# Will this change to a Trainium2 kernel pass its check?

The kernel runs 3 model parts in a row (internvit, dcn, santa) on the 8 cores of one Trainium2 chip. It is written with Tile and Bass and kept as a source tree under src/, which a build step joins into one file. The check builds it, runs it in the instruction-level simulator with the race detector on, and compares the outputs with a reference. The source before the change passes.

## The change

~~~diff
--- a/src/internvit/enter.py
+++ b/src/internvit/enter.py
@@ -19,15 +19,19 @@
         turn.block(4)
         turn.block(5)
         xa = [turn.out[i] for i in range(2, 4)]
-        keys = proj.heads(1, 0, pp[1][:, 0, :], xa)
-        proj.spread(1, 0, pp[1][:, 0, :], keys, lambda: proj.inverses([pp[2][:, i, :] for i in range(2)], pp[1][:, 1, :]))
+        kbank, qbank = pp[1][:, 0, :], pp[1][:, 1, :]
+        proj.heads(1, 0, kbank, xa)
         turn.block(6)
         turn.block(7)
         xb = [turn.out[i] for i in range(4, 8)]
+        proj.inverses([pp[2][:, i, :] for i in range(2)], qbank)
+        proj.close(1, 0, kbank)
         f.pe.wait(proj.columns)
-        proj.spread(0, 0, pp[1][:, 1, :], proj.heads(0, 0, pp[1][:, 1, :], xa))
+        proj.heads(0, 0, qbank, xa)
+        proj.close(0, 0, qbank)
         f.pe.wait(proj.done[1, 0, 1])
-        proj.spread(1, 1, pp[1][:, 0, :], proj.heads(1, 1, pp[1][:, 0, :], xb))
+        proj.heads(1, 1, kbank, xb)
+        proj.close(1, 1, kbank)
         turned = k.late.turn(f, turn.out[7], pp[3][:, 1, :].bitcast(BF16))
         f.pe.wait(proj.spreadable)
         proj.values(0, vbank[0], xa, 0)
@@ -38,7 +42,8 @@
         proj.values(1, vbank[1], xb, 1)
         att.max_unit(f, 0, 2)
         f.pe.wait(proj.done[0, 0, 1])
-        proj.spread(0, 1, pp[1][:, 1, :], proj.heads(0, 1, pp[1][:, 1, :], xb))
+        proj.heads(0, 1, qbank, xb)
+        proj.close(0, 1, qbank)
         att.max_unit(f, 0, 3)
         projected = att.projected(f)
         f.pe.wait(proj.done["v", 1], proj.done["v", 0])
--- a/src/internvit/ln1.py
+++ b/src/internvit/ln1.py
@@ -12,32 +12,34 @@
         v.loaded.append(f.load(f.sp, k.sems.x[i], v.xs[i][:], x[256 * i : 256 * i + 256, :].rearrange("(p t) c -> p t c", t=2)))
         f.finish(v.loaded[i], v.xs[i])
     quarter(0)
-    for i, n in enumerate(("g_a", "b_a")):
-        f.load(f.sp, k.sems.early, v.gb[:, i, :], ins[cfg.N + n].rearrange("(p j) -> p j", p=P))
-    for b, n in enumerate("qkv"):
-        e = f.load(f.sp, k.sems.early, v.brow[0:1, b, :], ins[cfg.N + "b_" + n].rearrange("(o c) -> o c", o=1))
-    k.spid = k.nc.sync.partition_id()
-    xl = f.load(f.sp, k.sems.own[0], v.xl[:], x[bass.ds(k.spid * P, P), :])
     for b, n in enumerate("qkv"):
         f.finish(f.load(f.sp, k.sems.w[b], v.wraw[:, b], ins[cfg.N + "w_" + n].rearrange("(p j) c -> p j c", p=P)), v.wraw)
     for i in range(1, 4):
         quarter(i)
+    xl = f.load(f.act, k.sems.own[0], v.xl[:], x[bass.ds(k.nc.scalar.partition_id() * P, P), :])
+    for i, n in enumerate(("g_a", "b_a")):
+        f.load(f.act, k.sems.early, v.gb[:, i, :], ins[cfg.N + n].rearrange("(p j) -> p j", p=P))
+    for b, n in enumerate("qkv"):
+        e = f.load(f.act, k.sems.early, v.brow[0:1, b, :], ins[cfg.N + "b_" + n].rearrange("(o c) -> o c", o=1))
+    k.nc.scalar.preload_act_table_set(LOG_EXP)
     f.finish(k.late.load(f, f.act, k.sems.late), v.pk1)
     return xl, e
+def padding(k, v):
+    with k.flows.section("vit_padding") as f:
+        f.finish(f.dve.tick(k.nc.vector.memset(v.srall[:], 0.0)), v.srall)
+        f.finish(f.dve.tick(k.nc.vector.memset(v.lift[:], 0.0)), v.lift)
 def statistics(k, v):
     nc, c, pp = k.nc, k.c, k.arena.pp
     with k.flows.section("vit_statistics") as f:
-        nc.scalar.preload_act_table_set(LOG_EXP)
         xl, e = start_loads(k, f, v)
         fixed_parts(k, f, v)
-        warm(k, pp[1][:, 0, :], 24)
-        m = f.dve.tick(nc.vector.memset(v.bsel[:], 0.0))
-        f.dve.wait(m, e)
-        nc.vector.tensor_copy(v.gain[:], v.gb[:, 0, :])
-        m = f.dve.tick(nc.vector.tensor_copy(v.bsel[:, :, 3:6], v.gb[:, 1, :].unsqueeze(2).broadcast_to([P, cfg.KB, 3])))
-        f.finish(m, v.bsel, v.gain, v.gb, v.brow)
+        warm(k, pp[1][:, 0, :], 18)
+        bm = f.dve.tick(nc.vector.memset(v.bsel[:], 0.0))
         f.dve.wait(statistics_of(k, f, v.st6, v.xl, 2, xl))
         m = aggregate(k, f, [v.mr[:, 0:2]], [v.st6[:]])
+        f.dve.wait(bm, e)
+        nc.vector.tensor_copy(v.gain[:], v.gb[:, 0, :])
+        f.finish(f.dve.tick(nc.vector.tensor_copy(v.bsel[:, :, 3:6], v.gb[:, 1, :].unsqueeze(2).broadcast_to([P, cfg.KB, 3]))), v.bsel, v.gain, v.gb, v.brow)
         f.act.wait(m)
         m = f.act.tick(nc.scalar.activation(v.lnv[:], v.mr[:, 1:2], ACT.Ln, bias=c.eps6[:]))
         f.act.wait(m)
@@ -60,6 +62,7 @@
         m = f.dve.tick(nc.vector.tensor_copy(v.sr[0:ROWS, :], out))
         f.finish(m, v.sr, v.mr, v.t9, v.lnv, v.xl, v.st6, c.eps6, pp[2])
         f.finish(t, c.ident, c.ones, pp[1])
+        k.spid = k.nc.sync.partition_id()
         for b, pair in ((0, pp[0]), (1, pp[3])):
             f.finish(turn.out[b], v.xnT, pair)
 def fixed_parts(k, f, v):
--- a/src/internvit/qkv.py
+++ b/src/internvit/qkv.py
@@ -5,7 +5,7 @@
 class Project:
     def __init__(self, k, f, v):
         self.k, self.f, self.v, self.done = k, f, v, {}
-        rows = v.srall[0:ROWS].rearrange("p r c -> p (r c)")
+        rows = v.srall[:].rearrange("p r c -> p (r c)")
         self.halves = [rows[:, cfg.HALF * h : cfg.HALF * (h + 1)].rearrange("p (n t) -> p t n", t=2) for h in range(2)]
     def rows(self, half, b):
         return self.halves[half][:, b // 2, P * (b % 2) : P * (b % 2) + P]
@@ -34,25 +34,25 @@
     def inverses(self, banks, columns):
         f, v, nc, c = self.f, self.v, self.k.nc, self.k.c
         for half in range(2):
-            m = f.pe.tick(nc.tensor.matmul(banks[half], c.invs[0:ROWS, :], self.halves[half], start=True, stop=True))
+            m = f.pe.tick(nc.tensor.matmul(banks[half], c.invs[:], self.halves[half], start=True, stop=True))
             f.act.wait(m)
             self.spreadable = f.act.tick(nc.scalar.copy(v.rsb[:, half, :], banks[half]))
         for b in range(8):
-            ins = nc.tensor.matmul(columns[:, b : b + 1], self.rows(b // 4, b % 4), c.inv[0:ROWS, :], start=True, stop=True)
+            ins = nc.tensor.matmul(columns[:, b : b + 1], self.rows(b // 4, b % 4), c.inv[:], start=True, stop=True)
         m = f.pe.tick(ins)
         f.dve.wait(m)
         self.columns = f.dve.tick(nc.vector.tensor_copy(v.rscol[:], columns[:, 0:8]))
     def heads(self, i, half, bank, xt):
         f, v, nc = self.f, self.v, self.k.nc
         s = slice(half * cfg.HALF, (half + 1) * cfg.HALF)
-        f.pe.wait(self.scaled, *xt, self.const)
-        terms = [(v.ws[:, i, j, :], v.xnT[:, j, s]) for j in range(cfg.KB)]
-        return f.pe.tick(accumulate(self.k, bank, terms + [(v.lift[0:ROWS, P * i : P * (i + 1)], self.halves[half])]))
-    def spread(self, i, half, bank, m, before=None):
+        f.pe.wait(self.scaled, *xt)
+        for j in range(cfg.KB):
+            nc.tensor.matmul(bank, v.ws[:, i, j, :], v.xnT[:, j, s], start=j == 0, stop=False)
+    def close(self, i, half, bank):
         f, v, nc = self.f, self.v, self.k.nc
-        if before:
-            before()
         s = slice(half * cfg.HALF, (half + 1) * cfg.HALF)
+        f.pe.wait(self.const)
+        m = f.pe.tick(nc.tensor.matmul(bank, v.lift[:, P * i : P * (i + 1)], self.halves[half], start=False, stop=True))
         f.dve.wait(m, self.spreadable)
         for h in range(cfg.HEADS):
             a = slice(64 * h, 64 * h + 64)
@@ -64,7 +64,7 @@
         for b in (2 * part, 2 * part + 1):
             p = half * 4 + b
             terms = [(v.xnT[:, j, p * P : (p + 1) * P], v.ws[:, 2, j, :]) for j in range(cfg.KB)]
-            ins = accumulate(self.k, bank[:, b, :], terms + [(self.rows(half, b), v.lift[0:ROWS, 2 * P :])])
+            ins = accumulate(self.k, bank[:, b, :], terms + [(self.rows(half, b), v.lift[:, 2 * P :])])
         m = f.pe.tick(ins)
         if part:
             f.dve.wait(m, self.columns)
--- a/src/schedule.py
+++ b/src/schedule.py
@@ -12,6 +12,7 @@
     v, m, d, s = setup(k)
     pp, tiles = k.arena.pp, arrivals(v, m, d, s)
     att = Attend(k, v, (pp[0], pp[3]), [pp[2][:, i, :] for i in range(2)], [pp[1][:, i, :] for i in range(2)])
+    ln1.padding(k, v)
     with k.x.line(len(tiles), [t[:] for t in tiles]) as line:
         internvit(k, line, v, m, d, s, att)
         dcn(k, line, m, d, s)
~~~

## Review

The diff adds ln1.padding(k, v) to src/schedule.py and widens the row operands to all partitions. What stands around that call, and in which order do the sections run?

~~~text
$ cat -n src/schedule.py | sed -n '1,70p'
1	from src.common.types import P
2	from src.dcn import cross0, cross1, finish, weights
3	from src.internvit import enter, half_b, ln1
4	from src.internvit import mlp as vmlp
5	from src.internvit.attend import Attend
6	from src.outputs import store
7	from src.santa import config as santa
8	from src.santa import mlp as smlp
9	from src.santa.down import reduce
10	from src.setup import arrivals, setup
11	def run(k):
12	    v, m, d, s = setup(k)
13	    pp, tiles = k.arena.pp, arrivals(v, m, d, s)
14	    att = Attend(k, v, (pp[0], pp[3]), [pp[2][:, i, :] for i in range(2)], [pp[1][:, i, :] for i in range(2)])
15	    with k.x.line(len(tiles), [t[:] for t in tiles]) as line:
16	        internvit(k, line, v, m, d, s, att)
17	        dcn(k, line, m, d, s)
18	        tokens(k, line, m, d, s)
19	def internvit(k, line, v, m, d, s, att):
20	    ln1.statistics(k, v)
21	    line.gather(v.srall[0 : ln1.ROWS], v.sr[0 : ln1.ROWS], "R p c -> S p R c")
22	    enter.run(k, v, att)
23	    enter.to_owners(line, v.mixa, v.gotA)
24	    half_b.run(k, v, m, att)
25	    line.to_sibling(m.hA[:, 1], m.hA[:, 0])
26	    enter.to_owners(line, v.mixb, v.gotB)
27	    vmlp.first(k, v, m)
28	    line.to_sibling(m.hB[:, 1], m.hB[:, 0])
29	    line.to_sibling(m.gA[:], m.sA[:])
30	    vmlp.total(k, m, "A")
31	    line.gather(d.yT, m.y0A, "R p k j -> S p R k j")
32	    vmlp.second_up(k, m, lambda f: weights.load_rows(k, f, d, (s.bd, santa.N + "b_down")), lambda f: weights.fold(k, f), d.flag)
33	    line.meet(d.flags, d.flag)
34	def dcn(k, line, m, d, s):
35	    cross0.run(k, d)
36	    for x1all, x1h, d2got, d2p in ((d.x1allA, d.x1hA, d.d2gotA, d.d2pA), (d.x1allB, d.x1hB, d.d2gotB, d.d2pB)):
37	        line.gather(x1all, x1h, "R p m c -> S p R m c")
38	        line.swap(d2got, d2p, "R p s c -> s p R c")
39	    cross1.run(k, d)
40	    for stall, st, h2all, h2 in ((d.stallA, d.stA, d.h2allA, d.h2A), (d.stallB, d.stB, d.h2allB, d.h2B)):
41	        line.gather(stall, st, "R p b c -> S p R b c")
42	        line.gather(h2all, h2, "R p c -> S p R c")
43	    finish.run(k, d, m, s)
44	    line.gather(s.st3all, d.st3, "R p b c -> S p R b c")
45	    line.gather(s.yall, d.y1T, "R p m t -> S p R m t")
46	    for every, half in ((s.every1a, 0), (s.every1b, 1)):
47	        line.to_first(lambda r: every[:, r], d.y1[:, 2 * half : 2 * half + 2], every)
48	def tokens(k, line, m, d, s):
49	    smlp.run_up(k, s, m)
50	    store(k, s, "0a")
51	    store(k, s, "1")
52	    line.to_sibling(m.gB[:], m.sB[:])
53	    vmlp.total(k, m, "B")
54	    smlp.run_down(k, s, m)
55	    line.swap(s.got0, s.part0, "R p s t -> s p R t")
56	    line.to_first(lambda r: s.every0[:, r], m.y0r[:], s.every0)
57	    line.swap(s.got1, s.part1, "R p s t -> s p R t")
58	    store(k, s, "0b")
59	    for i in range(2):
60	        reduce(k, s, d, i)
61	        for every, n, y2 in ((s.every2a[i], P, s.y2a[i]), (s.every2b[i], 64, s.y2b[i])):
62	            line.to_first(lambda r: every[0:n, r], y2[0:n], every, own=False)
63	    store(k, s, "2.0")
64	    store(k, s, "2.1")
~~~

The added call would stand between lines 14 and 15, before the line is opened, and line 21 gathers v.srall[0 : ln1.ROWS] after statistics. From the diff's hunks of src/internvit/ln1.py: which instructions wait on what, and who writes bsel, brow and xl?

~~~text
$ cat -n src/internvit/ln1.py | sed -n '1,80p'
1	import concourse.bass as bass
2	from src.internvit import config as cfg
3	from src.common.norm import aggregate
4	from src.common.norm import statistics as statistics_of
5	from src.common.pe import warm
6	from src.common.types import ACT, LOG_EXP, P
7	ROWS = 9
8	DVE_COPIES = (3, 5)
9	def start_loads(k, f, v):
10	    ins, x, v.loaded = k.ins, k.ins[cfg.N + "x"], []
11	    def quarter(i):
12	        v.loaded.append(f.load(f.sp, k.sems.x[i], v.xs[i][:], x[256 * i : 256 * i + 256, :].rearrange("(p t) c -> p t c", t=2)))
13	        f.finish(v.loaded[i], v.xs[i])
14	    quarter(0)
15	    for i, n in enumerate(("g_a", "b_a")):
16	        f.load(f.sp, k.sems.early, v.gb[:, i, :], ins[cfg.N + n].rearrange("(p j) -> p j", p=P))
17	    for b, n in enumerate("qkv"):
18	        e = f.load(f.sp, k.sems.early, v.brow[0:1, b, :], ins[cfg.N + "b_" + n].rearrange("(o c) -> o c", o=1))
19	    k.spid = k.nc.sync.partition_id()
20	    xl = f.load(f.sp, k.sems.own[0], v.xl[:], x[bass.ds(k.spid * P, P), :])
21	    for b, n in enumerate("qkv"):
22	        f.finish(f.load(f.sp, k.sems.w[b], v.wraw[:, b], ins[cfg.N + "w_" + n].rearrange("(p j) c -> p j c", p=P)), v.wraw)
23	    for i in range(1, 4):
24	        quarter(i)
25	    f.finish(k.late.load(f, f.act, k.sems.late), v.pk1)
26	    return xl, e
27	def statistics(k, v):
28	    nc, c, pp = k.nc, k.c, k.arena.pp
29	    with k.flows.section("vit_statistics") as f:
30	        nc.scalar.preload_act_table_set(LOG_EXP)
31	        xl, e = start_loads(k, f, v)
32	        fixed_parts(k, f, v)
33	        warm(k, pp[1][:, 0, :], 24)
34	        m = f.dve.tick(nc.vector.memset(v.bsel[:], 0.0))
35	        f.dve.wait(m, e)
36	        nc.vector.tensor_copy(v.gain[:], v.gb[:, 0, :])
37	        m = f.dve.tick(nc.vector.tensor_copy(v.bsel[:, :, 3:6], v.gb[:, 1, :].unsqueeze(2).broadcast_to([P, cfg.KB, 3])))
38	        f.finish(m, v.bsel, v.gain, v.gb, v.brow)
39	        f.dve.wait(statistics_of(k, f, v.st6, v.xl, 2, xl))
40	        m = aggregate(k, f, [v.mr[:, 0:2]], [v.st6[:]])
41	        f.act.wait(m)
42	        m = f.act.tick(nc.scalar.activation(v.lnv[:], v.mr[:, 1:2], ACT.Ln, bias=c.eps6[:]))
43	        f.act.wait(m)
44	        nc.scalar.activation(v.mr[:, 1:2], v.lnv[:], ACT.Exp, scale=0.5)
45	        m = f.act.tick(nc.scalar.activation(v.mr[:, 2:3], v.lnv[:], ACT.Exp, scale=-0.5))
46	        f.dve.wait(m)
47	        m = f.dve.tick(nc.vector.tensor_copy(v.t9[:, :, 0], v.mr[:]))
48	        nc.vector.tensor_copy(v.t9[:, :, 2], v.mr[:])
49	        f.dve.wait(m)
50	        m = f.dve.tick(nc.vector.tensor_sub(v.t9[:, :, 1], v.mr[:], v.t9[:, :, 0]))
51	        turn = Turn(k, f, v)
52	        f.pe.wait(v.loaded[0])
53	        turn.block(0)
54	        turn.block(1)
55	        warm(k, pp[1][:, 0, :], 16)
56	        f.pe.wait(m)
57	        out = pp[2][0:ROWS, 0, 0:P]
58	        t = f.pe.tick(nc.tensor.matmul(out, v.t9[:].rearrange("p a b -> p (a b)"), c.ident[:], start=True, stop=True))
59	        f.dve.wait(t)
60	        m = f.dve.tick(nc.vector.tensor_copy(v.sr[0:ROWS, :], out))
61	        f.finish(m, v.sr, v.mr, v.t9, v.lnv, v.xl, v.st6, c.eps6, pp[2])
62	        f.finish(t, c.ident, c.ones, pp[1])
63	        for b, pair in ((0, pp[0]), (1, pp[3])):
64	            f.finish(turn.out[b], v.xnT, pair)
65	def fixed_parts(k, f, v):
66	    parts = ((v.va[:, 0, :, 64:128], 1.0, ()), (v.va[:, 1, :, 0:64], 1.0, (v.va,)), (v.mneg[:], 0.0, (v.mneg,)))
67	    parts += ((v.ka[64:128, :, :], 0.0, ()), (v.qa[64:128, :, :], 0.0, (v.qa,)), (v.ka[64:65, :, :], 1.0, (v.ka,)))
68	    for part, value, tensors in parts:
69	        m = f.pool.tick(k.nc.gpsimd.memset(part, value))
70	        f.pool.wait(m)
71	        f.finish(m, *tensors)
72	def own_loads(k, f, v):
73	    for i in range(2):
74	        own = f.load(f.sp, k.sems.own[1], v.xo[64 * i : 64 * i + 64, :], k.ins[cfg.N + "x"][bass.ds(k.spid * cfg.OWN + cfg.HALF * i, cfg.OWN), :])
75	    f.finish(own, v.xo)
76	class Turn:
77	    def __init__(self, k, f, v):
78	        self.k, self.f, self.v = k, f, v
79	        self.banks = [k.arena.pp[i][:].rearrange("p b (k q) -> p (b k) q", k=4) for i in (0, 3)]
80	        self.turned, self.out = {}, {}
~~~

The schedule lines above place the padding call before the line opens; where its tiles lie was not shown there. From the diff's names: where are lift, srall, invs, inv, partition_id and the early semaphore written or read over all of src?

~~~text
$ grep -rnE '\blift\b|srall|\binvs?\b|partition_id|\bspid\b|sems\.(early|own)|\bearly\b' src
src/outputs.py:4:    rows = lambda out, in_: k.nc.sync.dma_start(out=out, in_=in_, cond=k.spid == 0)
src/internvit/plan.py:14:    "srall": ([8, 128], BF16, 63488),
src/internvit/plan.py:21:    "lift": ([384], BF16, 69632),
src/internvit/enter.py:18:        proj.lift()
src/internvit/enter.py:58:        f.finish(projected, v.xnT, v.srall, v.lift, k.c.invs, k.c.inv)
src/internvit/qkv.py:8:        rows = v.srall[0:ROWS].rearrange("p r c -> p (r c)")
src/internvit/qkv.py:23:    def lift(self):
src/internvit/qkv.py:33:        self.const = f.dve.tick(nc.vector.scalar_tensor_tensor(v.lift[0:ROWS, :], v.head[0:ROWS, :], c.turn[0:ROWS, :], v.tail[0:ROWS, :], ALU.mult, ALU.add))
src/internvit/qkv.py:37:            m = f.pe.tick(nc.tensor.matmul(banks[half], c.invs[0:ROWS, :], self.halves[half], start=True, stop=True))
src/internvit/qkv.py:41:            ins = nc.tensor.matmul(columns[:, b : b + 1], self.rows(b // 4, b % 4), c.inv[0:ROWS, :], start=True, stop=True)
src/internvit/qkv.py:50:        return f.pe.tick(accumulate(self.k, bank, terms + [(v.lift[0:ROWS, P * i : P * (i + 1)], self.halves[half])]))
src/internvit/qkv.py:67:            ins = accumulate(self.k, bank[:, b, :], terms + [(self.rows(half, b), v.lift[0:ROWS, 2 * P :])])
src/internvit/ln1.py:16:        f.load(f.sp, k.sems.early, v.gb[:, i, :], ins[cfg.N + n].rearrange("(p j) -> p j", p=P))
src/internvit/ln1.py:18:        e = f.load(f.sp, k.sems.early, v.brow[0:1, b, :], ins[cfg.N + "b_" + n].rearrange("(o c) -> o c", o=1))
src/internvit/ln1.py:19:    k.spid = k.nc.sync.partition_id()
src/internvit/ln1.py:20:    xl = f.load(f.sp, k.sems.own[0], v.xl[:], x[bass.ds(k.spid * P, P), :])
src/internvit/ln1.py:74:        own = f.load(f.sp, k.sems.own[1], v.xo[64 * i : 64 * i + 64, :], k.ins[cfg.N + "x"][bass.ds(k.spid * cfg.OWN + cfg.HALF * i, cfg.OWN), :])
src/schedule.py:21:    line.gather(v.srall[0 : ln1.ROWS], v.sr[0 : ln1.ROWS], "R p c -> S p R c")
src/common/consts.py:11:    "invs": ([P], BF16, 1152),
src/common/consts.py:12:    "inv": ([1], BF16, 1408),
src/common/consts.py:32:        nc.vector.tensor_add(c.invs[:], c.identf[:, 6:7].broadcast_to([P, P]), c.identf[:, 7:8].broadcast_to([P, P]))
src/common/consts.py:33:        nc.vector.tensor_add(c.inv[:], c.identf[:, 6:7], c.identf[:, 7:8])
src/setup.py:14:    k.sems = SimpleNamespace(x=some("x", 4), own=some("own", 2), w=some("w", 3), early=sem("early"), late=sem("late"), tail=sem("tail"))
src/setup.py:29:    k.pid = k.nc.vector.partition_id()
src/setup.py:32:    return [v.srall, v.gotA, v.gotB, *(getattr(m, n + h) for n in "hg" for h in "AB"), d.yT, d.flags, d.x1allA, d.d2gotA, d.x1allB, d.d2gotB, d.stallA, d.stallB, d.h2allA, d.h2allB, s.st3all, s.yall, s.every0, s.every1a, s.every1b, s.got0, s.got1, *s.every2a, *s.every2b]
~~~

In ln1.py, lines 52 to 58 put a transpose matmul on the tensor engine after the waits; brow and bsel are released at line 38. The grep put srall at byte 63488 and lift at 69632 of src/internvit/plan.py, and enter.py line 58 releases both. The hazards are padding zeroing bytes another live tile holds, zeros landing after gathered rows, missing waits, and count mixing on early. Which tiles share those bytes?

~~~text
$ cat -n src/internvit/plan.py | sed -n '1,60p'
1	from src.common.types import BF16, F32
2	ENTER = {
3	    "xnT": ([8, 1024], BF16, 0),
4	    **{f"xs{i}": ([2, 1024], BF16, 16384 + 4096 * i) for i in range(4)},
5	    "rsb": ([2, 512], F32, 32768),
6	    "xl": ([1024], BF16, 36864),
7	    "pT": ([4, 512], BF16, 81920),
8	    "rc": ([512], F32, 86016),
9	    "wraw": ([3, 8, 128], BF16, 79872),
10	    "ws": ([3, 8, 128], BF16, 45056),
11	    "qa": ([2, 1024], BF16, 51200),
12	    "ka": ([2, 1024], BF16, 55296),
13	    "va": ([2, 8, 128], BF16, 59392),
14	    "srall": ([8, 128], BF16, 63488),
15	    "mixa": ([512], BF16, 63488),
16	    "mixb": ([512], BF16, 64512),
17	    "gotA": ([8, 64], BF16, 65536),
18	    "gotB": ([8, 64], BF16, 66560),
19	    "xo": ([1024], BF16, 67584),
20	    "xb": ([8, 128], F32, 69632),
21	    "lift": ([384], BF16, 69632),
22	    "head": ([384], BF16, 70400),
23	    "tail": ([384], F32, 71168),
24	    "sr": ([128], BF16, 72704),
25	    "bsel": ([8, 9], BF16, 72960),
26	    "rscol": ([8], F32, 73120),
27	    "lnv": ([1], F32, 73152),
28	    "t9": ([3, 3], BF16, 73184),
29	    "pk1": ([128], BF16, 73984),
30	    "gain": ([8], F32, 74496),
31	    "gb": ([2, 8], BF16, 74592),
32	    "cols1": ([64], F32, 74656),
33	    "cols1b": ([64], BF16, 74912),
34	    "brow": ([3, 128], BF16, 75168),
35	    "st6": ([2, 6], F32, 76000),
36	    "mr": ([3], F32, 76064),
37	    "mneg": ([2, 4, 72], BF16, 76512),
38	}
39	MLP = {
40	    "hA": ([2, 8, 64], BF16, 79872),
41	    "xhA": ([8, 64], BF16, 49152),
42	    "xhB": ([8, 64], BF16, 82944),
43	    "sqA": ([8, 64], BF16, 50176),
44	    "sqB": ([8, 64], BF16, 84992),
45	    "rsA": ([64], F32, 73728),
46	    "rsB": ([64], F32, 86272),
47	    "x2A": ([8, 64], F32, 40960),
48	    "cA": ([8, 64], F32, 43008),
49	    "x2B": ([8, 64], F32, 45056),
50	    "cB": ([8, 64], F32, 47104),
51	    "sA": ([8, 64], BF16, 49152),
52	    "sB": ([8, 64], BF16, 50176),
53	    "hid": ([16, 128], BF16, 51200),
54	    "y0A": ([8, 64], BF16, 59392),
55	    "y0B": ([8, 64], BF16, 60416),
56	    "y0r": ([512], BF16, 61440),
57	    "hB": ([2, 8, 64], BF16, 67584),
58	    "ob": ([8], F32, 77664),
59	    "db": ([8], F32, 77696),
60	    "gA": ([8, 64], BF16, 77824),
~~~

The plan gives srall 8*128*2 = 2048 bytes from 63488 to 65536, shared with mixa and mixb, and lift 384*2 = 768 bytes from 69632 to 70400, shared with xb. The widened operands also reach invs and inv, which the grep showed at lines 32 and 33 of consts.py. Are their partitions from 9 up written with zeros?

~~~text
$ cat -n src/common/consts.py | sed -n '1,60p'
1	from src.common.arena import CONST_AT, CONST_BYTES
2	from src.common.types import ALU, BF16, F32, P
3	PLACES = {
4	    "identf": ([P], F32, 0),
5	    "ident": ([P], BF16, 512),
6	    "ones": ([P], BF16, 768),
7	    "eps6": ([1], F32, 1024),
8	    "eps5": ([1], F32, 1056),
9	    "neg": ([9], BF16, 1088),
10	    "pos": ([9], BF16, 1120),
11	    "invs": ([P], BF16, 1152),
12	    "inv": ([1], BF16, 1408),
13	    "rest": ([1], F32, 1440),
14	    "turn": ([1], F32, 1472),
15	}
16	def make(k):
17	    c, nc = k.arena.place("const", PLACES, CONST_AT, CONST_BYTES), k.nc
18	    k.c = c
19	    with k.flows.section("consts") as f:
20	        m = f.pool.tick(nc.gpsimd.memset(c.identf[:], 1.0))
21	        f.pool.wait(m)
22	        m = f.pool.tick(nc.gpsimd.affine_select(out=c.identf[:], in_=c.identf[:], compare_op=ALU.is_equal, fill=0.0, base=0, pattern=[[-1, P]], channel_multiplier=1))
23	        f.dve.wait(m)
24	        nc.vector.tensor_copy(c.ident[:], c.identf[:])
25	        nc.vector.memset(c.ones[:], 1.0)
26	        nc.vector.memset(c.eps6[:], 1e-6)
27	        nc.vector.memset(c.eps5[:], 1e-5)
28	        for t, at, value in ((c.neg, 0, -1.0), (c.pos, 3, 1.0)):
29	            m = f.dve.tick(nc.vector.memset(t[:], 0.0))
30	            f.dve.wait(m)
31	            nc.vector.memset(t[:, at : at + 3], value)
32	        nc.vector.tensor_add(c.invs[:], c.identf[:, 6:7].broadcast_to([P, P]), c.identf[:, 7:8].broadcast_to([P, P]))
33	        nc.vector.tensor_add(c.inv[:], c.identf[:, 6:7], c.identf[:, 7:8])
34	        m = f.dve.tick(nc.vector.tensor_add(c.rest[:], c.identf[:, 2:3], c.identf[:, 5:6]))
35	        f.dve.wait(m)
36	        f.dve.tick(nc.vector.tensor_scalar(c.turn[:], c.rest[:], -2.0, 1.0, ALU.mult, ALU.add))
37	        f.end(*(getattr(c, n) for n in PLACES), lanes=("dve",))
~~~

On consts.py lines 22, 32 and 33 invs and inv are sums of identity columns 6 and 7, written on all partitions and zero from partition 9 up, so these widened operands are sound. The diff opens and closes the accumulations separately. In enter.py, in which banks do the reordered groups sit, what waits stand before each reuse, and what is released at the end?

~~~text
$ cat -n src/internvit/enter.py | sed -n '1,75p'
1	from src.internvit.ln1 import Turn, own_loads
2	from src.internvit.qkv import Project
3	from src.common.pe import warm
4	from src.common.types import BF16
5	def to_owners(line, mix, got):
6	    line.swap(got, mix[:].rearrange("p (s q) -> p s q", s=8), "R p s q -> s p R q")
7	def run(k, v, att):
8	    pp = k.arena.pp
9	    with k.flows.section("vit_attention") as f:
10	        own_loads(k, f, v)
11	        k.stream.issue(f, "down3")
12	        turn, proj = Turn(k, f, v), Project(k, f, v)
13	        vbank = [pp[2][:, i, :].rearrange("p (b c) -> p b c", b=4) for i in range(2)]
14	        proj.bias_rows(pp[2][:, 1, :])
15	        proj.scale_weights()
16	        turn.block(2)
17	        turn.block(3)
18	        proj.lift()
19	        turn.block(4)
20	        turn.block(5)
21	        xa = [turn.out[i] for i in range(2, 4)]
22	        keys = proj.heads(1, 0, pp[1][:, 0, :], xa)
23	        proj.spread(1, 0, pp[1][:, 0, :], keys, lambda: proj.inverses([pp[2][:, i, :] for i in range(2)], pp[1][:, 1, :]))
24	        turn.block(6)
25	        turn.block(7)
26	        xb = [turn.out[i] for i in range(4, 8)]
27	        f.pe.wait(proj.columns)
28	        proj.spread(0, 0, pp[1][:, 1, :], proj.heads(0, 0, pp[1][:, 1, :], xa))
29	        f.pe.wait(proj.done[1, 0, 1])
30	        proj.spread(1, 1, pp[1][:, 0, :], proj.heads(1, 1, pp[1][:, 0, :], xb))
31	        turned = k.late.turn(f, turn.out[7], pp[3][:, 1, :].bitcast(BF16))
32	        f.pe.wait(proj.spreadable)
33	        proj.values(0, vbank[0], xa, 0)
34	        att.max_unit(f, 0, 0, [proj.done[1, 0, 0], proj.done[0, 0, 0], proj.done[1, 1, 0], turn.out[6]])
35	        proj.values(0, vbank[0], xa, 1)
36	        att.max_unit(f, 0, 1, [turned])
37	        proj.values(1, vbank[1], xb, 0)
38	        proj.values(1, vbank[1], xb, 1)
39	        att.max_unit(f, 0, 2)
40	        f.pe.wait(proj.done[0, 0, 1])
41	        proj.spread(0, 1, pp[1][:, 1, :], proj.heads(0, 1, pp[1][:, 1, :], xb))
42	        att.max_unit(f, 0, 3)
43	        projected = att.projected(f)
44	        f.pe.wait(proj.done["v", 1], proj.done["v", 0])
45	        warm(k, pp[2][:, 1, :], 22)
46	        att.max_row(f, 0)
47	        warm(k, pp[2][:, 1, :], 6)
48	        att.mixfree = [proj.done[1, 1, 1], proj.done[0, 1, 1]]
49	        f.pe.wait(proj.done[0, 1, 1])
50	        att.stage(f, 0, True)
51	        att.stage(f, 1, True, v.mixa)
52	        att.stage(f, 2, True, v.mixa)
53	        last = att.read[att.blocks - 1]
54	        f.finish(att.mixfree[1], v.mixa, v.rc)
55	        f.finish(att.exps[att.blocks - 1], pp[2])
56	        f.finish(att.row[3], v.qa, pp[0], pp[3])
57	        f.finish(last, pp[1], v.qa, v.ka, v.va, v.pT, k.c.ident)
58	        f.finish(projected, v.xnT, v.srall, v.lift, k.c.invs, k.c.inv)
59	        for mark in (proj.scaled, proj.biased):
60	            f.finish(mark, v.wraw)
61	        f.finish(proj.done[0, 1, 1], v.rsb)
62	        f.finish(proj.done["v", 1], v.rscol)
63	        f.finish(proj.const, v.head, v.tail, k.c.rest, k.c.turn)
64	        f.finish(proj.scaled, v.gain)
65	        f.finish(turned, v.cols1, v.cols1b)
66	        f.finish(att.rowed, v.mneg, v.ws, v.brow, v.bsel, v.pk1, k.c.ones, k.c.neg, k.c.pos)
~~~

The line 58 release of projected for srall, lift, invs and inv was printed by the earlier grep. From the diff's hunks of src/internvit/qkv.py: what do scale, lift, const, spreadable and done wait on, in order, and over which bytes do the lift writers run?

~~~text
$ cat -n src/internvit/qkv.py | sed -n '1,80p'
1	from src.internvit import config as cfg
2	from src.internvit.ln1 import ROWS
3	from src.common.pe import accumulate
4	from src.common.types import ALU, P
5	class Project:
6	    def __init__(self, k, f, v):
7	        self.k, self.f, self.v, self.done = k, f, v, {}
8	        rows = v.srall[0:ROWS].rearrange("p r c -> p (r c)")
9	        self.halves = [rows[:, cfg.HALF * h : cfg.HALF * (h + 1)].rearrange("p (n t) -> p t n", t=2) for h in range(2)]
10	    def rows(self, half, b):
11	        return self.halves[half][:, b // 2, P * (b % 2) : P * (b % 2) + P]
12	    def bias_rows(self, bank):
13	        f, v, nc, c = self.f, self.v, self.k.nc, self.k.c
14	        self.lifts = bank[0:ROWS, 0:384]
15	        for j in range(cfg.KB):
16	            nc.tensor.matmul(self.lifts, v.bsel[:, j, :], v.wraw[:, :, j, :], start=j == 0, stop=False)
17	        self.biased = f.pe.tick(nc.tensor.matmul(self.lifts, c.pos[0:1, :], v.brow[0:1, :, :], start=False, stop=False))
18	    def scale_weights(self):
19	        f, v, nc = self.f, self.v, self.k.nc
20	        for j in range(cfg.KB):
21	            ins = nc.vector.tensor_scalar(v.ws[:, :, j, :], v.wraw[:, :, j, :], v.gain[:, j : j + 1], None, ALU.mult)
22	        self.scaled = f.dve.tick(ins)
23	    def lift(self):
24	        f, v, nc, c, out = self.f, self.v, self.k.nc, self.k.c, self.lifts
25	        f.pe.wait(self.scaled)
26	        for j in range(cfg.KB):
27	            ins = nc.tensor.matmul(out, c.neg[:], v.ws[:, :, j, :], start=False, stop=j == cfg.KB - 1)
28	        m = f.pe.tick(ins)
29	        f.dve.wait(m)
30	        nc.vector.tensor_copy(v.head[0:ROWS, :], out)
31	        m = f.dve.tick(nc.vector.tensor_scalar(v.tail[0:ROWS, :], out, c.rest[0:ROWS, :], None, ALU.mult))
32	        f.dve.wait(m)
33	        self.const = f.dve.tick(nc.vector.scalar_tensor_tensor(v.lift[0:ROWS, :], v.head[0:ROWS, :], c.turn[0:ROWS, :], v.tail[0:ROWS, :], ALU.mult, ALU.add))
34	    def inverses(self, banks, columns):
35	        f, v, nc, c = self.f, self.v, self.k.nc, self.k.c
36	        for half in range(2):
37	            m = f.pe.tick(nc.tensor.matmul(banks[half], c.invs[0:ROWS, :], self.halves[half], start=True, stop=True))
38	            f.act.wait(m)
39	            self.spreadable = f.act.tick(nc.scalar.copy(v.rsb[:, half, :], banks[half]))
40	        for b in range(8):
41	            ins = nc.tensor.matmul(columns[:, b : b + 1], self.rows(b // 4, b % 4), c.inv[0:ROWS, :], start=True, stop=True)
42	        m = f.pe.tick(ins)
43	        f.dve.wait(m)
44	        self.columns = f.dve.tick(nc.vector.tensor_copy(v.rscol[:], columns[:, 0:8]))
45	    def heads(self, i, half, bank, xt):
46	        f, v, nc = self.f, self.v, self.k.nc
47	        s = slice(half * cfg.HALF, (half + 1) * cfg.HALF)
48	        f.pe.wait(self.scaled, *xt, self.const)
49	        terms = [(v.ws[:, i, j, :], v.xnT[:, j, s]) for j in range(cfg.KB)]
50	        return f.pe.tick(accumulate(self.k, bank, terms + [(v.lift[0:ROWS, P * i : P * (i + 1)], self.halves[half])]))
51	    def spread(self, i, half, bank, m, before=None):
52	        f, v, nc = self.f, self.v, self.k.nc
53	        if before:
54	            before()
55	        s = slice(half * cfg.HALF, (half + 1) * cfg.HALF)
56	        f.dve.wait(m, self.spreadable)
57	        for h in range(cfg.HEADS):
58	            a = slice(64 * h, 64 * h + 64)
59	            ins = nc.vector.scalar_tensor_tensor((v.qa, v.ka)[i][0:64, h, s], bank[a, :], (cfg.SCALE, 1.0)[i], v.rsb[a, half, :], ALU.mult, ALU.mult)
60	            self.done[i, half, h] = f.dve.tick(ins)
61	    def values(self, half, bank, xt, part):
62	        f, v, nc = self.f, self.v, self.k.nc
63	        f.pe.wait(self.scaled, *xt, self.const)
64	        for b in (2 * part, 2 * part + 1):
65	            p = half * 4 + b
66	            terms = [(v.xnT[:, j, p * P : (p + 1) * P], v.ws[:, 2, j, :]) for j in range(cfg.KB)]
67	            ins = accumulate(self.k, bank[:, b, :], terms + [(self.rows(half, b), v.lift[0:ROWS, 2 * P :])])
68	        m = f.pe.tick(ins)
69	        if part:
70	            f.dve.wait(m, self.columns)
71	            for h in range(cfg.HEADS):
72	                c = slice(64 * h, 64 * h + 64)
73	                ins = nc.vector.tensor_mul(v.va[:, h, 4 * half : 4 * half + 4, c], bank[:, :, c], v.rscol[:, 4 * half : 4 * half + 4].unsqueeze(2).broadcast_to([P, 4, 64]))
74	            self.done["v", half] = f.dve.tick(ins)
~~~

The schedule passes the arrival tiles, with srall first in src/setup.py line 32, to k.x.line before any gather. Padding zeroes this tile in a section ahead of that. Where are line, gather, section, finish and end defined, so that the order between local zeros and remote rows can be read?

~~~text
$ grep -rnE 'def (line|gather|section|finish|end|load|wait|tick|place|accumulate|warm|aggregate|statistics|turn|setup|arrivals|_*enter_*|_*exit_*)\b|^class ' src
src/internvit/norm2.py:5:class Half:
src/internvit/norm2.py:42:    def finish(self):
src/internvit/feed.py:4:class Up:
src/internvit/attend.py:6:class Attend:
src/internvit/qkv.py:5:class Project:
src/internvit/ln1.py:27:def statistics(k, v):
src/internvit/ln1.py:76:class Turn:
src/dcn/cross0.py:12:class HalfCross:
src/common/params.py:2:class Pack:
src/common/params.py:9:    def load(self, f, lane, sem):
src/common/params.py:15:    def turn(self, f, loaded, psum):
src/common/norm.py:3:def statistics(k, f, st, x, n, *ready):
src/common/norm.py:9:def aggregate(k, f, mv, parts):
src/common/arena.py:13:class Arena:
src/common/arena.py:27:    def place(self, layer, places, area=WORK_AT, limit=WORK_BYTES):
src/common/flow.py:4:class Lane:
src/common/flow.py:7:    def tick(self, ins):
src/common/flow.py:11:    def wait(self, *marks):
src/common/flow.py:16:class Flow:
src/common/flow.py:21:    def load(self, lane, sem, out, in_):
src/common/flow.py:25:    def finish(self, mark, *tensors):
src/common/flow.py:27:    def end(self, *tensors, lanes=ENGINES):
src/common/flow.py:31:class Flows:
src/common/flow.py:38:    def section(self, name):
src/common/stream.py:1:class Stream:
src/common/exchange.py:5:class Line:
src/common/exchange.py:11:    def gather(self, out, mine, pattern, **wait):
src/common/exchange.py:40:class Exchange:
src/common/exchange.py:44:    def line(self, n, outs):
src/common/pe.py:2:def accumulate(k, out, terms, **flags):
src/common/pe.py:7:def turn(k, out, src, exact=False):
src/common/pe.py:14:def warm(k, bank, n):
src/common/kernel.py:6:class Kernel:
src/common/kernel.py:10:    def __enter__(self):
src/common/kernel.py:16:    def __exit__(self, *a):
src/setup.py:11:def setup(k):
src/setup.py:31:def arrivals(v, m, d, s):
src/santa/up.py:15:class Norm:
src/build.py:43:class Module:
src/build.py:158:def load(name):
(41 lines in all)
~~~

bias_rows puts lifts into pp[2] bank 1 (enter.py 14); inverses overwrites this bank, and heads loses the wait on const (qkv.py 48) that kept it behind the DVE reads at qkv.py 30 and 31. The grep located Line and Exchange in exchange.py. What do line and gather in exchange.py name of srall before a peer writes rows 0 to 8 there?

~~~text
$ cat -n src/common/exchange.py | sed -n '1,75p'
1	from contextlib import contextmanager
2	from concourse import mybir
3	from concourse.replica_groups import get_cc_xor_peer_info, get_hbm_peer
4	from src.common.types import CORES, GROUPS
5	class Line:
6	    def __init__(self, tc, cc):
7	        self.tc, self.cc, self.used = tc, cc, 0
8	    def _sem(self):
9	        self.used += 1
10	        return self.cc.sems[self.used - 1]
11	    def gather(self, out, mine, pattern, **wait):
12	        sem = self._sem()
13	        inc = self.cc.remote_dma_broadcast_einops(out[:], mine[:], remote_sem=sem, repeat=pattern)
14	        self.cc.wait_inc(sem, inc, acquire=[out[:]], **wait)
15	    def meet(self, flags, flag):
16	        self.gather(flags, flag, "R p c -> S p R c", block_collective=True)
17	    def swap(self, out, mine, pattern):
18	        sem = self._sem()
19	        inc = self.cc.remote_dma_broadcast_einops(out[:], mine[:], remote_sem=sem, rearrange=pattern)
20	        self.cc.wait_inc(sem, inc, acquire=[out[:]])
21	    def to_sibling(self, out, mine):
22	        sem = self._sem()
23	        for arm in self.tc.SwitchCoreId([mybir.EngineType.Pool], n=128):
24	            peer = get_hbm_peer(arm.pa)
25	            self.cc.remote_dma(out, mine, remote_sem=sem, pid=peer.peer_pid, routing_id=peer.peer_routing_id, dma_engine_mask=peer.peer_dma_mask)
26	        self.cc.wait_inc(sem, 16, acquire=[out])
27	    def to_first(self, slot, mine, every, own=True):
28	        sem = self._sem()
29	        route = lambda core, rank, node: get_cc_xor_peer_info(core, rank, node_id_4=node)
30	        total = sum(bin(route(r, r, 0).peer_dma_mask).count("1") for r in range(1, CORES))
31	        if own:
32	            self.tc.nc.sync.dma_start(out=slot(0), in_=mine)
33	        for arm in self.tc.SwitchCoreId([mybir.EngineType.Pool], n=128):
34	            rank = arm.logical % CORES
35	            if rank:
36	                to = route(arm.logical, rank, arm.node_id_4)
37	                self.cc.remote_dma(slot(rank), mine, remote_sem=sem, pid=to.peer_pid, routing_id=to.peer_routing_id, dma_engine_mask=to.peer_dma_mask)
38	            else:
39	                self.cc.wait_inc(sem, total, acquire=[every[:]])
40	class Exchange:
41	    def __init__(self, k):
42	        self.k = k
43	    @contextmanager
44	    def line(self, n, outs):
45	        with self.k.tc.collective(replica_groups=GROUPS, sems=n, shared_outs=outs) as cc:
46	            yield Line(self.k.tc, cc)
~~~

Whether the gather holds peers behind the zeros is open. Another open question is the pp[2] bank 1 overwrite. Turn, begun at ln1.py line 76, is called for blocks 6 and 7 before inverses: what does each block wait on before writing its bank, and which engine copies block 5?

~~~text
$ cat -n src/internvit/ln1.py | sed -n '76,105p'
76	class Turn:
77	    def __init__(self, k, f, v):
78	        self.k, self.f, self.v = k, f, v
79	        self.banks = [k.arena.pp[i][:].rearrange("p b (k q) -> p (b k) q", k=4) for i in (0, 3)]
80	        self.turned, self.out = {}, {}
81	    def block(self, b):
82	        f, v, nc, k = self.f, self.v, self.k.nc, self.k
83	        i, t = b // 2, b % 2
84	        at = cfg.HALF * (i // 2) + 256 * t + P * (i % 2)
85	        bank = self.banks[b % 2]
86	        x = v.xs[i][:, t, :].rearrange("p (f j) -> p j f", j=cfg.KB)
87	        f.pe.wait(self.out.get(b - 2))
88	        for j in range(cfg.KB):
89	            ins = nc.tensor.matmul(bank[:, j, :], x[:, j, :], k.c.ident[:], start=True, stop=True)
90	        self.turned[b] = f.pe.tick(ins)
91	        lane, copy = (f.dve, nc.vector.tensor_copy) if b in DVE_COPIES else (f.act, nc.scalar.copy)
92	        lane.wait(self.turned[b])
93	        self.out[b] = lane.tick(copy(v.xnT[:, :, at : at + P], bank))
94	        if t:
95	            f.finish(self.turned[b], v.xs[i])
~~~

The class grep located Lane, Flow and Flows in flow.py. The diff adds a section with two memsets on DVE and moves loads to the ACT lane. What do tick, wait, load, finish and section do with counts, and can loads on another lane mix with other increments?

~~~text
$ cat -n src/common/flow.py | sed -n '1,60p'
1	from contextlib import contextmanager
2	ENGINES = ("pe", "act", "dve", "pool", "sp")
3	SETS = 3
4	class Lane:
5	    def __init__(self, eng, sem, section):
6	        self.eng, self.sem, self.section, self.n, self.seen = eng, sem, section, 0, {}
7	    def tick(self, ins):
8	        ins.then_inc(self.sem, 1)
9	        self.n += 1
10	        return (self.sem, self.n, self.section)
11	    def wait(self, *marks):
12	        for mark in marks:
13	            if mark is not None and mark[2] == self.section and self.seen.get(id(mark[0]), 0) < mark[1]:
14	                self.seen[id(mark[0])] = mark[1]
15	                self.eng.wait_ge(mark[0], mark[1])
16	class Flow:
17	    def __init__(self, done, lanes, section):
18	        self.done, self.lanes, self.section, self.loads = done, lanes, section, {}
19	        for name, lane in lanes.items():
20	            setattr(self, name, lane)
21	    def load(self, lane, sem, out, in_):
22	        lane.eng.dma_start(out=out, in_=in_).then_inc(sem, 16)
23	        self.loads[sem] = self.loads.get(sem, 0) + 16
24	        return (sem, self.loads[sem], self.section)
25	    def finish(self, mark, *tensors):
26	        self.done.setdefault(mark[:2], []).extend(t[:] for t in tensors)
27	    def end(self, *tensors, lanes=ENGINES):
28	        for name in lanes:
29	            if self.lanes[name].n:
30	                self.finish((self.lanes[name].sem, self.lanes[name].n), *tensors)
31	class Flows:
32	    def __init__(self, tc):
33	        nc = tc.nc
34	        self.tc, self.count = tc, 0
35	        self.engines = dict(pe=nc.tensor, act=nc.scalar, dve=nc.vector, pool=nc.gpsimd, sp=nc.sync)
36	        self.sems = [{e: tc.alloc_semaphore(f"{e}{i}") for e in ENGINES} for i in range(SETS)]
37	    @contextmanager
38	    def section(self, name):
39	        sems = self.sems[self.count % SETS]
40	        self.count += 1
41	        done = {}
42	        flow = Flow(done, {e: Lane(self.engines[e], sems[e], self.count) for e in ENGINES}, self.count)
43	        with self.tc.tile_critical(name=name, done=done):
44	            yield flow
45	            for lane in flow.lanes.values():
46	                if lane.n:
47	                    done.setdefault((lane.sem, lane.n), [])
48	            for sem, n in flow.loads.items():
49	                done.setdefault((sem, n), [])
~~~

exchange.py 45 hands the arrival tiles to collective as shared_outs, but those lines did not show whether it waits for earlier local writes. In ln1.py, block 7 waits on out[5], a DVE copy issued after const, so flow.py's counts order inverses. The flow also rotates SETS = 3 semaphore sets, which the new section shifts. What do the docs state of shared_outs and tile_critical?

~~~text
$ grep -rnE 'shared_outs|tile_critical|acquire=|wait_inc|semaphores? .*(clear|reset|reuse)' docs
(library or docs, not printed)
~~~

The docs grep pointed to 02-tile.md lines 87, 118 and 161: shared_outs is one place to list a tile for the signal that allows other cores' writes, sections get no automatic inner waits, and listed semaphores have count rules. Those lines did not show how shared_outs treats earlier local writes, nor how the counts of the rotated sets carry over; both stay open. Does the changed kernel build and match the reference?

## Verdict

1. The change widens the rank-9 products to all partitions after zeroing srall and lift, splits heads from close, moves inverses after blocks 6 and 7, and moves small loads to the ACT queue.
2. Zeros: consts.py 22, 32 and 33 make invs and inv zero from partition 9 up. plan.py 14 and 21 give srall 63488 to 65536 and lift 69632 to 70400; head starts at 70400. The ENTER tiles sharing them are mixa, mixb and xb. Of other layers, only the MLP places up to gA were read (plan.py 39 to 60); none of those shares these bytes.
3. Bank reuse weighs most: lifts (enter.py 14) shares pp[2] bank 1 with inverses. The wait on const in heads (qkv.py 48) guarded it. Now block 7 waits on out[5] (ln1.py 87), a DVE copy (ln1.py 8) traced after const (enter.py 18 to 20); DVE counts are in order (flow.py 7 to 15), so the reads are over. close waits on const and spreadable.
4. The open group in kbank is not touched by inverses, whose columns use qbank; heads(0, 0) still follows the wait on columns.
5. early: the grep shows ln1.py 16 and 18, five loads, 5 * 16 = 80, so mark e covers them. own[0] and own[1] stay separate; spid is set before own_loads.
6. Zeros against remote rows: padding precedes the collective, which lists srall in shared_outs (exchange.py 45); likely the signal waits for them. This stays open, as does the shift of the three semaphore sets, likely harmless because every section rotates alike.

Forecast: passes.

## The check

~~~text
tile_stack_internvit_dcn_santa.py: 36 modules, 1504 lines
Relative error of output 0 in the simulator: 2.667e-03
Relative error of output 1 in the simulator: 4.490e-03
Relative error of output 2 in the simulator: 5.117e-03
1 passed
~~~

## What the pass rests on

The check answered that the changed kernel builds and matches the reference on all three outputs. What a pass does not show is the guard of pp[2] bank 1. This patch moves the copy of block 5 to the ACT lane, so that block 7 no longer waits on a DVE count past const. Does the race detector then name a conflict between the DVE reads of lifts and inverses?

In the changed order, inverses overwrites pp[2] bank 1, whose lifts are read by DVE in Project.lift. The tensor engine is held back by block 7's wait on out[5], because block 5 is copied by DVE after those reads. With block 5 copied by ACT, the last DVE count that the tensor engine waits on before inverses is out[3], traced before lift. The wait in close comes too late. The overwrite and the DVE reads of lifts that fill head and tail are then unordered, and a data race should be reported.

~~~diff
--- a/src/internvit/ln1.py
+++ b/src/internvit/ln1.py
@@ -5,7 +5,7 @@
 from src.common.pe import warm
 from src.common.types import ACT, LOG_EXP, P
 ROWS = 9
-DVE_COPIES = (3, 5)
+DVE_COPIES = (3,)
 def start_loads(k, f, v):
     ins, x, v.loaded = k.ins, k.ins[cfg.N + "x"], []
     def quarter(i):
~~~

A PSUM bank conflict is likely: the build should succeed, and worker 1 should raise PsumBankConflict in PSUM, in pp[2] bank 1, between the second invs matmul of inverses and a DVE read of lifts in Project.lift.

~~~text
tile_stack_internvit_dcn_santa.py: 36 modules, 1504 lines
E   concourse.bass_interp.WorkerRaceCondition: Worker process crashed during simulation: 1 (exit code 1), 2 (exit code 1), 3 (exit code 1), 4 (exit code 1), 5 (exit code 1), 6 (exit code 1), 7 (exit code 1), 8 (exit code 1)
E   Worker 1 raised bass_rust.PsumBankConflict: PSUM bank conflict (core 0): PE WRITE(pp2) and the earlier DVE READ(pp2) both use PSUM bank 5, partitions 0-31, and nothing orders them: the earlier instruction is DVE instruction #35 and engine PE is only synchronized with DVE instructions through #33. Two engines may not access one 2048-byte PSUM bank within the same 32-partition quadrant at the same time, reads included and whether or not their bytes overlap (here partitions 0-8 on DVE and 0-127 on PE): the bank is one single-ported RAM per partition and the hardware does not arbitrate. On trn2 the NEFF runs to completion and NRT reports TRAINIUM_NC_ERROR_TYPE_PSUM_COLLISION (NRT_EXEC_COMPLETED_WITH_ERR, code 1004), a colliding read can return corrupted data and a colliding Activation or DVE write is mostly dropped; measured for every pairing of a PE write, an Activation read or write and a DVE read or write in one block, clean across quadrants and across banks. Order the two with a semaphore wait, or put them on different banks. (neuron-cc's scheduler fences such pairs, in a pass co
E   Prior Instruction I-489 : DVE TensorScalarPtr out=[dt.float32@timed_kernel/vit_tail_172_set:[[384, 9], [1, 384]]] in=[dt.float32@pp2_set+512:[[1024, 9], [1, 384]], dt.float32@timed_kernel/const_rest_124_set:[[1, 9], [1, 1]]] op0=AluOpType.mult reverse0=False op1=AluOpType.bypass reverse1=False apply_transpose=False is_tensor_scalar_addr=False is_scalar_tensor_tensor=False is_tensor_tensor_scan=False negate_second_output=False  update:S[dve0]++1 layer=timed_kernel
E   Current Instruction I-547 :  PE Matmult out=[dt.float32@pp2_set+512:[[1024, 128], [1, 512]]] in=[dt.bfloat16@timed_kernel/vit_srall_163_set+512:[[1024, 128], [1, 2], [2, 256]], dt.bfloat16@timed_kernel/const_invs_122_set:[[128, 128], [1, 128]]] start_tensor_calc=True stop_tensor_calc=True tile_size=(128, 128) tile_position=(0, 0)  update:S[pe0]++1 layer=timed_kernel
E   Prior READ AP: PhysicalAccessPattern(ap=[[1024, 9], [1, 384]], offset=512, dtype=dt.float32, dynamic_ap_info=None, memref='pp2', memsetref='pp2_set', shape_register=None, bass_ap=None)
E   Current WRITE AP: PhysicalAccessPattern(ap=[[1024, 128], [1, 512]], offset=512, dtype=dt.float32, dynamic_ap_info=None, memref='pp2', memsetref='pp2_set', shape_register=None, bass_ap=None)
E   Prior Instruction Traceback:
E     File "test_sim_stack_internvit_dcn_santa.py", line 1161, in test_tile_stack_internvit_dcn_santa
E       _rtest()
E     File "test_sim_stack_internvit_dcn_santa.py", line 867, in test_tile_stack_internvit_dcn_santa
E       _ret = tile_stack_internvit_dcn_santa_kernel(tc, ins, outs)
E     File "src/main.py:23, in tile_stack_internvit_dcn_santa_kernel
E       schedule__run(k)
E     File "src/schedule.py:17, in schedule__run
E       schedule__internvit(k, line, v, m, d, s, att)
E     File "src/schedule.py:23, in schedule__internvit
E       internvit_enter__run(k, v, att)
E     File "src/internvit/enter.py:18, in internvit_enter__run
E       proj.lift()
E     File "src/internvit/qkv.py:31, in lift
E       m = f.dve.tick(nc.vector.tensor_scalar(v.tail[0:internvit_ln1__ROWS, :], out, c.rest[0:internvit_ln1__ROWS, :], None, common_types__ALU.mult))
E   Current Instruction Traceback:
E     File "test_sim_stack_internvit_dcn_santa.py", line 1161, in test_tile_stack_internvit_dcn_santa
E       _rtest()
E     File "test_sim_stack_internvit_dcn_santa.py", line 867, in test_tile_stack_internvit_dcn_santa
E       _ret = tile_stack_internvit_dcn_santa_kernel(tc, ins, outs)
E     File "src/main.py:23, in tile_stack_internvit_dcn_santa_kernel
E       schedule__run(k)
E     File "src/schedule.py:17, in schedule__run
E       schedule__internvit(k, line, v, m, d, s, att)
E     File "src/schedule.py:23, in schedule__internvit
E       internvit_enter__run(k, v, att)
E     File "src/internvit/enter.py:27, in internvit_enter__run
E       proj.inverses([pp[2][:, i, :] for i in range(2)], qbank)
E     File "src/internvit/qkv.py:37, in inverses
E       m = f.pe.tick(nc.tensor.matmul(banks[half], c.invs[:], self.halves[half], start=True, stop=True))
E   (The other workers' errors are in this exception's `raised`, and on stderr.)
1 failed
~~~

## Why

In src/internvit/enter.py the changed order runs proj.inverses after turn.block(7). Its second matmul overwrites pp[2] bank 1, from which DVE reads lifts in qkv.py lines 30 and 31. Block 7 makes PE wait on out[5], a DVE copy traced after const, so those reads come first. With DVE_COPIES cut to (3,), worker 1 raised PsumBankConflict between the matmul of qkv.py line 37 and the DVE read of line 31: PE was synchronized with DVE only through #33, and the read was #35. That isolates this guard; no run isolates the zeroing of srall and lift, the moved loads or the shifted semaphore sets. In these versions, the overwrite by inverses held where PE had first waited on a DVE count at or past const, and failed where its last DVE wait lay before the reads of lifts.

Read before the verdict: src/schedule.py:1-70, src/internvit/ln1.py:1-80, src/internvit/plan.py:1-60, src/common/consts.py:1-60, src/internvit/enter.py:1-75, src/internvit/qkv.py:1-80, src/common/exchange.py:1-75, src/internvit/ln1.py:76-105, src/common/flow.py:1-60.
